# Will this change to a Trainium2 kernel pass its check?

The kernel runs 3 model parts in a row (starcoder3, gmlpb, pe) on the 8 cores of one Trainium2 chip. It is written with Tile and Bass and kept as a source tree under src/, which a build step joins into one file. The check builds it, runs it in the instruction-level simulator with the race detector on, and compares the outputs with a reference. The source before the change passes.

## The change

~~~diff
--- a/src/common/root.py
+++ b/src/common/root.py
@@ -1,9 +1,30 @@
-from src.common.exchange import meeting
-from src.common.kern import BF16
-def rows_out(k, name, rows, out, tiles, first=0, stream="late"):
+from concourse import mybir
+from concourse.libnrt import PhysicalAddress, get_dma_mask_from_physical, logical_to_physical_core_id
+from src.common.kern import BF16, CORES, EVERYONE
+def send_to_root(k, out, pieces, stream="late"):
+    with k.tc.collective(replica_groups=EVERYONE, shared_outs=[out], sems=1, stream=stream, entry_for_body_only=True) as cc:
+        for arm in k.tc.SwitchCoreId([mybir.EngineType.Pool]):
+            rank = arm.logical % CORES
+            first = arm.logical - rank
+            places = [logical_to_physical_core_id(first + r, arm.node_id_4) for r in range(CORES)]
+            root = PhysicalAddress.from_phys(places[0], node_id=arm.node_id_4)
+            masks = [get_dma_mask_from_physical(place, places[0]) for place in places]
+            for place_of, rows in pieces:
+                cc.remote_dma(
+                    place_of(rank),
+                    rows,
+                    remote_sem=cc.sems[0],
+                    pid=root.pnc,
+                    routing_id=root.rid,
+                    dma_engine_mask=masks[rank],
+                )
+            if rank == 0:
+                arrivals = sum(bin(mask).count("1") for mask in masks) * len(pieces)
+                cc.wait_inc(cc.sems[0], arrivals, acquire=[out])
+def rows_out(k, name, rows, out, tiles, first=0):
     n, width = len(tiles), rows.shape[-1]
     all_ = k.nc.dram_tensor(name, [n, 8, 16, width], BF16)
-    with meeting(k, [all_[:]], stream) as meet:
-        meet.gather(all_[:], rows.rearrange_multi_partition("(t p) f -> t p f", t=n), "R t p f -> S t R p f")
-    k.sp.dma_start(out=out, in_=all_[:].rearrange("t r p f -> (t r p) f")[:, first:])
+    pieces = [(lambda r, t=t: all_[t, r], rows[16 * t : 16 * t + 16, :]) for t in range(n)]
+    send_to_root(k, all_[:], pieces)
+    k.sp.dma_start(out=out, in_=all_[:].rearrange("t r p f -> (t r p) f")[:, first:], cond=k.pid == 0)
 
~~~

## Review

The diff replaces the meeting gather in rows_out with send_to_root, where rank 0 announces arrivals on cc.sems[0]; the output DMA in rows_out is conditioned on k.pid. Which files call rows_out, meeting and collective, and with which stream or entry arguments?

~~~text
$ grep -rnE 'rows_out|send_to_root|meeting\(|import.*meeting|\.collective\(|entry_for_body_only|k\.pid|self\.pid' src
src/starcoder3/layer.py:1:from src.common.exchange import meeting
src/starcoder3/layer.py:22:    with meeting(k, [m[f"sc_h{g}"][:] for g in range(4)] + [m["sc_k_raw"][:], m["sc_v"][:]]) as meet:
src/starcoder3/layer.py:38:    with meeting(k, outs) as meet:
src/starcoder3/layer.py:93:    with meeting(k, [m[f"sc_low_recv{t}"][:] for t in range(TILES)]) as meet:
src/starcoder3/rest.py:1:from src.common.exchange import meeting
src/starcoder3/rest.py:4:from src.common.root import rows_out
src/starcoder3/rest.py:26:            with meeting(k, [k.mem[f"sc_high_recv{t}"][:]], "late") as meet:
src/starcoder3/rest.py:47:            rows_out(k, f"y0_high{t}", rows, k.outs[0][128 * t : 128 * t + 128, 512:], [t], 512)
src/pe/layer.py:1:from src.common.exchange import meeting
src/pe/layer.py:4:from src.common.root import rows_out
src/pe/layer.py:15:    with meeting(k, [m["pe_h"][:]]) as meet:
src/pe/layer.py:19:    rows_out(k, "y1", m["gm_y"][:], k.outs[1][:, :], range(4))
src/pe/layer.py:25:    with meeting(k, recv + [m["pe_h2"][:]]) as meet:
src/pe/layer.py:37:    with meeting(k, recv) as meet:
src/pe/layer.py:51:    rows_out(k, "y2", m["pe_y"][:], k.outs[2][:, :], range(TILES))
src/common/kern.py:14:        self.pid = nc.sync.partition_id()
src/common/rows.py:6:        pairs.append((out[OWN * n : OWN * n + OWN, :], dram[bass.ds(k.pid * OWN + P * t, OWN), :]))
src/common/root.py:1:from src.common.exchange import meeting
src/common/root.py:3:def rows_out(k, name, rows, out, tiles, first=0, stream="late"):
src/common/root.py:6:    with meeting(k, [all_[:]], stream) as meet:
src/common/vectors.py:20:                row, at = rows[self.used[page] : self.used[page] + 1, 0:size], self.k.pid * own + first
src/common/exchange.py:20:def meeting(k, outs, stream=None, n=None):
src/common/exchange.py:21:    with k.tc.collective(replica_groups=EVERYONE, shared_outs=outs, sems=n or len(outs), stream=stream) as cc:
src/gmlpb/layer.py:1:from src.common.exchange import meeting
src/gmlpb/layer.py:3:from src.common.root import rows_out
src/gmlpb/layer.py:22:    with meeting(k, outs) as meet:
src/gmlpb/layer.py:43:        rows_out(k, "y0_low", m["sc_y0"][:], k.outs[0][:, 0:512], range(5))
src/gmlpb/loads.py:11:    return vector[bass.ds(k.pid * OWN + first, OWN)].unsqueeze(0)
src/gmlpb/loads.py:28:        loads.append((f"gm_{name}{b}", [(k.mem[f"gm_{name}{b}"][:], w[:, :, bass.ds(k.pid * OWN + first, OWN)])]))
src/gmlpb/loads.py:33:        (f"gm_wout{b}{i}", [(k.mem[f"gm_wout{b}{i}"][:], w[bass.ds(k.pid * OWN + first, size), :])])
~~~

The grep found rows_out calls in starcoder3/rest.py line 47, pe/layer.py lines 19 and 51, and gmlpb/layer.py line 43; meeting calls collective at exchange.py line 21, and no line in the list sets entry_for_body_only. What does exchange.py do for entry, semaphores and destinations in the old gather?

~~~text
$ cat -n src/common/exchange.py | sed -n '1,60p'
1	from contextlib import contextmanager
2	from src.common.kern import EVERYONE
3	class Meeting:
4	    def __init__(self, cc):
5	        self.cc, self.turn = cc, 0
6	    def exchange(self, out, mine, whole=None, **pattern):
7	        sem = self.cc.sems[self.turn]
8	        self.turn += 1
9	        n = self.cc.remote_dma_broadcast_einops(out, mine, remote_sem=sem, **pattern)
10	        self.cc.wait_inc(sem, n, acquire=[out if whole is None else whole])
11	    def gather(self, out, mine, pattern):
12	        self.exchange(out, mine, repeat=pattern)
13	    def scatter(self, out, mine, pattern):
14	        self.exchange(out, mine, rearrange=pattern)
15	    def gather_turned(self, all_, own):
16	        self.gather(all_.rearrange("q c b t -> q c (b t)"), own[:].rearrange("q b t -> q (b t)"), "R q f -> S q R f")
17	    def scatter_rows(self, received, parts):
18	        self.scatter(received, parts, "R (S p) f -> S (R p) f")
19	@contextmanager
20	def meeting(k, outs, stream=None, n=None):
21	    with k.tc.collective(replica_groups=EVERYONE, shared_outs=outs, sems=n or len(outs), stream=stream) as cc:
22	        one = Meeting(cc)
23	        yield one
24	        assert one.turn == (n or len(outs)), "a semaphore of the meeting is not used"
~~~

The grep listed the call at starcoder3/rest.py line 47, which passes one tile in a list and a first column of 512. What is the shape of rows there, and does the tile list index from 0?

~~~text
$ cat -n src/starcoder3/rest.py | sed -n '1,60p'
1	from src.common.exchange import meeting
2	from src.common.order import Ring, section
3	from src.common.parts import Parts
4	from src.common.root import rows_out
5	from src.starcoder3 import down
6	from src.starcoder3.config import A, B, COLS, TILES
7	PIECES = COLS - 1
8	class Rest:
9	    def __init__(self, k, gaps):
10	        self.k, self.gaps, self.made, self.sent, self.summed, self.turn = k, gaps, 0, 0, 0, 0
11	    def fill(self, gap):
12	        n = self.gaps[gap]
13	        k, groups = self.k, range(self.made, min(self.made + n, PIECES * TILES))
14	        if not groups:
15	            return self.sums(n)
16	        self.turn += 1
17	        with section(k, f"sc_rest{self.turn}"):
18	            parts = Parts(k, Ring([6, 7]), ("act",))
19	            for g in groups:
20	                down.group(k, parts, g // PIECES, 1 + g % PIECES)
21	            parts.banks.over(k)
22	        self.made = groups.stop
23	    def send(self, most=1):
24	        k, complete = self.k, min(self.made // PIECES, self.sent + most)
25	        for t in range(self.sent, complete):
26	            with meeting(k, [k.mem[f"sc_high_recv{t}"][:]], "late") as meet:
27	                down.send(k, meet, "high", [t])
28	        self.sent = complete
29	    def sums(self, n):
30	        k, last = self.k, PIECES if self.sent < TILES else 2 * PIECES
31	        steps = range(self.summed, min(self.summed + n, last))
32	        if not steps or self.sent < A.n:
33	            return
34	        with section(k, f"sc_sums{self.summed}"):
35	            banks = Ring([6, 7])
36	            for i in steps:
37	                down.high_rows(k, (A, B)[i // PIECES], 1 + i % PIECES, banks, i % 2)
38	            banks.over(k)
39	        self.summed = steps.stop
40	    def output(self, tiles):
41	        k = self.k
42	        for t in tiles:
43	            chunk = A if t < B.first else B
44	            assert self.summed >= PIECES * (1 if chunk is A else 2)
45	            first = 16 * (t - chunk.first)
46	            rows = k.mem[f"sc_x1{chunk.name}"][first : first + 16, :]
47	            rows_out(k, f"y0_high{t}", rows, k.outs[0][128 * t : 128 * t + 128, 512:], [t], 512)
~~~

Line 21 of exchange.py opens collective without entry_for_body_only, and broadcast plus wait ran on every core's code; rest.py line 46 slices 16 rows and line 47 hands them over with a one-item list, so n is 1 and t is 0 in rows_out. Where does the library define entry_for_body_only, collective, SwitchCoreId, wait_inc and remote_dma?

~~~text
$ grep -rnE 'entry_for_body_only|def collective|def SwitchCoreId|def wait_inc|def remote_dma|def get_dma_mask_from_physical|def logical_to_physical_core_id|class PhysicalAddress|def from_phys' lib/concourse
(library or docs, not printed)
~~~

The grep pointed to lib/concourse/tile.py lines 2266 to 2312 and 2372 for collective and entry_for_body_only, and to lines 727, 1108 and 2623 of the same file for wait_inc, remote_dma and SwitchCoreId. What does entry_for_body_only promise?

~~~text
$ cat -n lib/concourse/tile.py | sed -n '2266,2345p'
(library or docs, not printed)
~~~

Lines 2280 to 2283 of tile.py make the flag a promise that no core relies on the entry barrier to learn that far cores have finished earlier work; one example given is their receipt of a send whose source is overwritten next; likely the source rows are at stake. What do the rest of _collective_alloc's description and code say about when a send's source is released?

~~~text
$ cat -n lib/concourse/tile.py | sed -n '2345,2424p'
(library or docs, not printed)
~~~

Lines 2363 to 2367 of tile.py require alternate_barrier_sems when a body's transfers do not tie each core to each other one, which a send to rank 0 does not; source release was not shown. Does the rest of _collective_alloc hold back a next ready signal when a core waited for nothing?

~~~text
$ cat -n lib/concourse/tile.py | sed -n '2424,2503p'
(library or docs, not printed)
~~~

Lines 2425 and 2482 to 2492 of tile.py hand the first ready signal the slots to wait for, the shared buffers to release (none on HBM pairs) and an issue-order token; a sender with no arrival may likely signal again early. The grep listed rows_out at pe/layer.py lines 19 and 51: which meetings follow the send there, and who rewrites the source rows?

~~~text
$ cat -n src/pe/layer.py | sed -n '1,60p'
1	from src.common.exchange import meeting
2	from src.common.order import Ring, section
3	from src.common.parts import Parts
4	from src.common.root import rows_out
5	from src.pe import attend, enter, loads, mlp, owned, qkv
6	from src.pe.config import TILES
7	def loads_all(k):
8	    k.stream.send([loads.tables(k), loads.w_qkv(k), loads.weights(k, "o"), loads.biases(k), loads.scales(k)])
9	    k.stream.send([loads.weights(k, "up"), loads.weights(k, "down")])
10	def send_parts(k, meet):
11	    for t in range(TILES):
12	        meet.scatter_rows(k.mem[f"pe_recv{t}"][:], k.mem[f"pe_part{t}"][:])
13	def run(k):
14	    m = k.mem
15	    with meeting(k, [m["pe_h"][:]]) as meet:
16	        enter.norm(k)
17	        meet.gather_turned(m["pe_h"][:], m["pe_h_own"])
18	    k.rest.send(TILES)
19	    rows_out(k, "y1", m["gm_y"][:], k.outs[1][:, :], range(4))
20	    enter.tables(k)
21	    k.rest.fill("pe_h")
22	    qkv.run(k)
23	    attend.run(k)
24	    recv = [m[f"pe_recv{t}"][:] for t in range(TILES)]
25	    with meeting(k, recv + [m["pe_h2"][:]]) as meet:
26	        send_parts(k, meet)
27	        k.rest.fill("pe_parts")
28	        with section(k, "pe_mid"):
29	            sums, turns = Ring([0, 1]), Ring([2, 3])
30	            ready = owned.collect(k, 0, m["pe_x4"], lambda cols: m["gm_y"][0:48, :], sums)
31	            owned.norm(k, ready, turns)
32	            sums.over(k)
33	            turns.over(k)
34	        meet.gather_turned(m["pe_h2"][:], m["pe_h2_own"])
35	        k.rest.fill("pe_h2")
36	    k.rest.output(range(4))
37	    with meeting(k, recv) as meet:
38	        with section(k, "pe_mlp"):
39	            banks, parts = Ring([0, 1, 2, 3]), Parts(k, Ring([4, 5, 6, 7]))
40	            ready = mlp.up(k, banks)
41	            mlp.down(k, parts, ready[-1])
42	            banks.over(k)
43	            parts.banks.over(k)
44	        send_parts(k, meet)
45	    k.rest.output([4])
46	    with section(k, "pe_end"):
47	        sums = Ring([0, 1])
48	        points = owned.collect(k, 1, m["pe_y"], lambda cols: m["pe_x4"][:, cols], sums)
49	        sums.over(k)
50	        k.over(points[-1], "pe_y")
51	    rows_out(k, "y2", m["pe_y"][:], k.outs[2][:, :], range(TILES))
~~~

Line 36 of pe/layer.py calls rest.output for four tiles, so four sends to rank 0 stand one behind another in the late stream; the writer of gm_y was not shown. Does any library file refuse or report such sends without alternate barrier semaphores, and where does it judge a barrier wait met by other increments?

~~~text
$ grep -rnE 'alternate_barrier_sems|_entry_is_for_its_body_only|tie every|ties every|next barrier|overtak|semaphore race|SemaphoreRace|sem_race' lib/concourse
(library or docs, not printed)
~~~

The grep pointed to tile.py line 2571, part of a message about a core that skips a wait and can signal the next barrier early, and to a SemaphoreRace class in race_detector.pyi line 42. When is that message raised, and does it apply to a body whose wait_inc stands in one branch of a SwitchCoreId?

~~~text
$ cat -n lib/concourse/tile.py | sed -n '2528,2607p'
(library or docs, not printed)
~~~

Lines 2567 to 2573 of tile.py refuse a body whose entry barrier is awaited in some but not all arms of a switch by partition id, unless the barrier path counts as waited; each branch of send_to_root issues a remote_dma, so that check likely passes. The earlier grep placed wait_inc at line 727. Does wait_inc allow a branch of one core, and what waits for its count?

~~~text
$ cat -n lib/concourse/tile.py | sed -n '727,806p'
(library or docs, not printed)
~~~

Lines 756 to 760 of tile.py allow different totals per branch: what depends on them inside a branch waits for that branch's count, and after the join for the largest, to which the other branches are padded. So the seven cores other than rank 0 wait for no arrival. Line 1108 of tile.py, from the earlier grep, holds remote_dma. What does it state about arrival counts and about when the source rows may be overwritten?

~~~text
$ cat -n lib/concourse/tile.py | sed -n '1105,1145p'
(library or docs, not printed)
~~~

Lines 1121 to 1123 of tile.py assign a DMA-complete semaphore that releases the source rows when no local_sem is passed, and send_to_root passes none; they state no arrival count. The barrier on the late stream stays open as a hazard: consecutive sends to rank 0 without alternate_barrier_sems. What does the check report for the changed kernel?

## Verdict

1. The change replaces rows_out's gather to all cores by sends to rank 0; rank 0 alone announces arrivals in send_to_root.
2. Before, exchange.py lines 9-10 broadcast and announced the arrivals on each core, so the next ready signal for the same key followed those arrivals, but for slots that the previous collective had settled (tile.py 2422-2425, 2489).
3. Source rows: with no local_sem passed, as here, tile.py 1121-1123 assigns a DMA-complete semaphore releasing them, which likely covers an overwrite hazard.
4. Build: tile.py 2567-2573 refuses a body whose entry barrier is awaited in some but not all arms of a switch by partition id, unless the barrier path counts as waited; each branch sends, so likely no refusal. Lines 756-760 allow different totals per branch and pad the others up to the largest at the join.
5. Arrival count: the set bits of the masks, summed over ranks, times pieces. The increment per send was not read, so this stays open with low weight. The conditional output DMA was not read either.
6. Weightiest: the barrier semaphores. Tile.py 2363-2367 demands alternate_barrier_sems when transfers do not tie every core to every other. A sender other than rank 0 awaits no arrival. After passing barrier N and sending, it can signal barrier N+1 on the same semaphore while another core still lacks a third core's signal N. That wait can be met by the wrong increment.
7. The pattern occurs: pe/layer.py line 36 calls rest.output for four tiles, and rest.py line 47 opens one late collective each. Line 2482 sends the signal at high priority, and its waits cover announced arrivals. The detector likely reports a semaphore race.

Forecast: semaphore race.

## The check

~~~text
tile_stack_starcoder3_gmlpb_pe.py: 51 modules, 1706 lines
E   concourse.bass_interp.WorkerRaceCondition: Worker process crashed during simulation: 1 (exit code 1), 2 (exit code 1), 3 (exit code 1), 4 (exit code 1), 5 (exit code 1), 6 (exit code 1), 7 (exit code 1), 8 (exit code 1)
E   Worker 1 raised bass_rust.SemaphoreRace: core 5 (I-8782) increments semaphore 254:monotonic_254 from 128 to 130 and is ordered neither after Pool (I-8209)'s wait for it >= 128 nor after core 4 (I-8202) (incremented it to 114), core 5 (I-8202) (incremented it to 116), core 1 (I-8202) (incremented it to 118), core 3 (I-8202) (incremented it to 120), core 7 (I-8202) (incremented it to 122), core 2 (I-8202) (incremented it to 124), core 6 (I-8202) (incremented it to 126), core 0 (I-8202) (incremented it to 128), which that wait counted: on hardware it may land first and be what that wait saw instead.
E   (The other workers' errors are in this exception's `raised`, and on stderr.)
1 failed
~~~

## Finding the cause

The check names semaphore 254, wait I-8209 for 128, and core 5's increment I-8782 to 130 ordered after neither the wait nor the I-8202 increments. Earlier grep output pointed to tile.py lines 1911 to 1998 on alternating sets and streams. May the late stream hold collectives both with and without alternating sets?

~~~text
$ cat -n lib/concourse/tile.py | sed -n '1940,2012p'
(library or docs, not printed)
~~~

On trn2, lines 1984 to 2003 of tile.py let a named stream hold both kinds with separate tokens as long as no collective in it has been given an entry. Earlier grep output pointed to lines 1857 to 1917 for the barrier keys. Which semaphores does the alternating kind allocate, and do the two kinds of one stream get separate keys?

~~~text
$ cat -n lib/concourse/tile.py | sed -n '1853,1925p'
(library or docs, not printed)
~~~

The worker 1 message names semaphore 254 alone, and each listed increment raises it by 2. Do the other workers report in check.log the same semaphore and instructions, or a second fault?

~~~text
$ grep -rnE 'SemaphoreRace:|RaceCondition:|Error:|semaphores? (left|free|in use)' check.log
30:bass_rust.SemaphoreRace: Pool (I-8207) waits for semaphore $254 monotonic_254 >= 128, which can be met by core 4 (I-8202) (incremented it to 114), core 5 (I-8202) (incremented it to 116), core 1 (I-8202) (incremented it to 118), core 3 (I-8202) (incremented it to 120), core 7 (I-8202) (incremented it to 122), core 2
46:bass_rust.SemaphoreRace: core 5 (I-8782) increments semaphore 254:monotonic_254 from 130 to 132 and is ordered neither after Pool (I-8205)'s wait for it >= 128 nor after core 6 (I-8202) (incremented it to 114), core 4 (I-8202) (incremented it to 116), core 5 (I-8202) (incremented it to 118), core 1 (I-8202) (increme
62:bass_rust.SemaphoreRace: core 6 (I-8782) increments semaphore 254:monotonic_254 from 130 to 132 and is ordered neither after Pool (I-8208)'s wait for it >= 128 nor after core 5 (I-8202) (incremented it to 114), core 4 (I-8202) (incremented it to 116), core 1 (I-8202) (incremented it to 118), core 3 (I-8202) (increme
78:bass_rust.SemaphoreRace: core 5 (I-8782) increments semaphore 254:monotonic_254 from 130 to 132 and is ordered neither after Pool (I-8212)'s wait for it >= 128 nor after core 2 (I-8202) (incremented it to 114), core 4 (I-8202) (incremented it to 116), core 5 (I-8202) (incremented it to 118), core 1 (I-8202) (increme
94:bass_rust.SemaphoreRace: core 5 (I-8782) increments semaphore 254:monotonic_254 from 130 to 132 and is ordered neither after Pool (I-8206)'s wait for it >= 128 nor after core 7 (I-8202) (incremented it to 114), core 4 (I-8202) (incremented it to 116), core 5 (I-8202) (incremented it to 118), core 1 (I-8202) (increme
110:bass_rust.SemaphoreRace: core 5 (I-8782) increments semaphore 254:monotonic_254 from 130 to 132 and is ordered neither after Pool (I-8213)'s wait for it >= 128 nor after core 3 (I-8202) (incremented it to 114), core 4 (I-8202) (incremented it to 116), core 5 (I-8202) (incremented it to 118), core 1 (I-8202) (increm
126:bass_rust.SemaphoreRace: core 5 (I-8782) increments semaphore 254:monotonic_254 from 128 to 130 and is ordered neither after Pool (I-8209)'s wait for it >= 128 nor after core 4 (I-8202) (incremented it to 114), core 5 (I-8202) (incremented it to 116), core 1 (I-8202) (incremented it to 118), core 3 (I-8202) (increm
142:bass_rust.SemaphoreRace: core 5 (I-8782) increments semaphore 254:monotonic_254 from 130 to 132 and is ordered neither after Pool (I-8211)'s wait for it >= 128 nor after core 1 (I-8202) (incremented it to 114), core 4 (I-8202) (incremented it to 116), core 5 (I-8202) (incremented it to 118), core 3 (I-8202) (increm
156:E   concourse.bass_interp.WorkerRaceCondition: Worker process crashed during simulation: 1 (exit code 1), 2 (exit code 1), 3 (exit code 1), 4 (exit code 1), 5 (exit code 1), 6 (exit code 1), 7 (exit code 1), 8 (exit code 1)
[cut]
~~~

The first grep listed gmlpb/layer.py line 43 as the rows_out call for y0_low over five tiles. What stands around that call?

~~~text
$ cat -n src/gmlpb/layer.py | sed -n '15,60p'
15	def prepare(k, b):
16	    positions.permute(k, b)
17	    positions.transpose(k, b)
18	    positions.constants(k, b)
19	def block(k, b, x, out):
20	    m = k.mem
21	    outs = [m["gm_h"][:], m["gm_allstats"][:]] + [m[f"gm_recv{t}"][:] for t in range(TILES)]
22	    with meeting(k, outs) as meet:
23	        k.rest.fill("gm_norm")
24	        rows.norm(k, b, x)
25	        meet.gather(m["gm_h"][:], m["gm_h_own"][:], "R q b t -> S q b R t")
26	        k.rest.fill("gm_h")
27	        features.gates(k, b)
28	        stats = m["gm_stats"][:].rearrange("p t s -> p (t s)")
29	        meet.gather(m["gm_allstats"][:].rearrange("p c t s -> p c (t s)"), stats, "R p f -> S p R f")
30	        features.values(k, b)
31	        if b == 0:
32	            prepare(k, 1)
33	        k.rest.fill("gm_stats")
34	        features.normalize(k, b)
35	        k.rest.fill("gm_mix")
36	        features.mix(k, b)
37	        features.output(k, b)
38	        for t in range(TILES):
39	            meet.scatter_rows(m[f"gm_recv{t}"][:], m[f"gm_part{t}"][:])
40	        k.rest.fill("gm_parts")
41	    k.rest.send(2)
42	    if b == 0:
43	        rows_out(k, "y0_low", m["sc_y0"][:], k.outs[0][:, 0:512], range(5))
44	    rows.collect(k, b, x, out)
45	def run(k):
46	    m = k.mem
47	    block(k, 0, lambda: m["sc_y0"][0:ROWS, :], "gm_x")
48	    block(k, 1, lambda: m["gm_x"][:], "gm_y")
~~~

Lines 1861 to 1892 of tile.py give the alternating kind its own key with two sets, and the remark at line 1893, on collectives with an entry, says that a later step may find no id left; check.log shows semaphore 254 for each worker. How does the library allocate these barrier semaphores late in a build?

~~~text
$ grep -rnE 'def _get_or_alloc_barrier_monotonic_sems|def _monotonic_semaphore_at|_monotonic_sem(aphore)?_(floor|limit|max|ids|next)|def alloc_monotonic|MONOTONIC' lib/concourse
(library or docs, not printed)
~~~

The grep pointed to bass.py line 1720 for _get_or_alloc_barrier_monotonic_sems; it shows no reservation. Under which conditions does that function hand out two more barrier semaphores after ordinary semaphores have been taken?

~~~text
$ cat -n lib/concourse/bass.py | sed -n '1715,1775p'
(library or docs, not printed)
~~~

Lines 1720 to 1727 of bass.py allocate barrier semaphores on first use of a key, with no condition printed there; whether free ids remain for two more was not shown. Does the collective in send_to_root pass the check when its barrier takes two semaphore sets in turn?

The message names barrier semaphore 254: a Pool wait for 128 (I-8209) counts eight I-8202 signals of 2 each, 114 to 128, and core 5's next signal I-8782 is ordered neither after that wait nor after the signals. In send_to_root, which the change put into root.py, rank 0 alone announces arrivals. Core 5 passes its barrier, sends, awaits nobody and signals the next barrier on the same semaphore, possibly before another core has received all eight earlier signals. Line 36 of pe/layer.py likely brings the two barriers together, since rest.output opens four such collectives in a row. The old gather made every core wait for every other. Lines 2363 to 2367 of tile.py require alternate_barrier_sems for a body that does not tie the cores; the change omits it.

~~~diff
--- a/src/common/root.py
+++ b/src/common/root.py
@@ -2,7 +2,7 @@
 from concourse.libnrt import PhysicalAddress, get_dma_mask_from_physical, logical_to_physical_core_id
 from src.common.kern import BF16, CORES, EVERYONE
 def send_to_root(k, out, pieces, stream="late"):
-    with k.tc.collective(replica_groups=EVERYONE, shared_outs=[out], sems=1, stream=stream, entry_for_body_only=True) as cc:
+    with k.tc.collective(replica_groups=EVERYONE, shared_outs=[out], sems=1, stream=stream, entry_for_body_only=True, alternate_barrier_sems=True) as cc:
         for arm in k.tc.SwitchCoreId([mybir.EngineType.Pool]):
             rank = arm.logical % CORES
             first = arm.logical - rank
~~~

The kernel likely builds and passes. A signal two barriers later on the same set follows a full barrier on the other set, so it is ordered after each core's earlier wait. The remaining risk is the arrival count of the sends or the pool of semaphore ids, neither of which was read to the end.

~~~text
tile_stack_starcoder3_gmlpb_pe.py: 51 modules, 1706 lines
Relative error of output 0 in the simulator: 4.863e-03
Relative error of output 1 in the simulator: 7.430e-03
Relative error of output 2 in the simulator: 7.908e-03
1 passed
~~~

## Why

In send_to_root (src/common/root.py) each core sends to rank 0, and rank 0 alone announces arrivals with cc.wait_inc, so another core awaits no arrival there before it signals the stream's next barrier. The run raised SemaphoreRace on semaphore 254: core 5's I-8782, from 128 to 130, is ordered neither after the Pool wait I-8209 for 128 nor after the eight I-8202 increments which that wait counted. The patch added only alternate_barrier_sems=True, and the check passed. The messages give no source lines; the two collectives that met are likely from k.rest.output(range(4)) in src/pe/layer.py. In these runs the sends to rank 0 failed without alternate_barrier_sems and held with it, while the earlier gather, with arrivals announced on every core, held without it.

Read before the verdict: src/common/exchange.py:1-60, src/starcoder3/rest.py:1-60, lib/concourse/tile.py:2266-2345, lib/concourse/tile.py:2345-2424, lib/concourse/tile.py:2424-2503, src/pe/layer.py:1-60, lib/concourse/tile.py:2528-2607, lib/concourse/tile.py:727-806, lib/concourse/tile.py:1105-1145.
